# Will this change to a Trainium2 kernel pass its check?

The kernel runs 4 model parts in a row (moonenc, mixerb, ret350, qwenmoe) on the 8 cores of one Trainium2 chip. It is written with Tile and Bass and kept as a source tree under src/, which a build step joins into one file. The check builds it, runs it in the instruction-level simulator with the race detector on, and compares the outputs with a reference. The source before the change passes.

## The change

~~~diff
--- a/src/schedule.py
+++ b/src/schedule.py
@@ -53,7 +53,8 @@
     todo = steps(k, ins, outs)
     for stage in STAGES:
         arena.enter(stage)
-        k.stream.pump(stage)
-        for step in todo.get(stage, ()):
-            step()
+        with tc.nc.named_scope(stage):
+            for step in todo.get(stage, ()):
+                step()
+            k.stream.pump(stage)
 
~~~

## Review

The diff moves k.stream.pump(stage) from before the steps of a stage to after them, inside a named_scope. In src/schedule.py, what are STAGES, which steps run in each stage, and what does arena.enter precede?

~~~text
$ cat -n src/schedule.py | sed -n '1,62p'
1	from src.common import consts, rank0
2	from src.common.arena import Arena, Buf
3	from src.common.base import BF16
4	from src.common.kernel import Kernel
5	from src.common.stream import Stream
6	from src.mixerb import channel_mlp, norm, plan as mixer_plan, start as mixer_start, token_mix
7	from src.moonenc import attention, mlp, out_proj, plan as moon_plan, qkv, start as moon_start
8	from src.qwenmoe import attention as qwen_attention, out_proj as qwen_out, plan as qwen_plan, qkv as qwen_qkv, start as qwen_start
9	from src.ret350 import mlp as ret_mlp, out_proj as ret_out, plan as ret_plan, qkvg, retention, start as ret_start
10	STAGES = ["setup", *moon_plan.STAGES, *mixer_plan.STAGES, *ret_plan.STAGES, *qwen_plan.STAGES, "end"]
11	SHARDS = ret_plan.SHARDS | qwen_plan.SHARDS
12	def hand_over_bufs():
13	    return [
14	        Buf("y0", (80, 416), BF16, "mx.norm", "mx.tok"),
15	        Buf("y1", (80, 768), BF16, "mx.chan", "rt.core"),
16	        Buf("y2", (64, 1024), BF16, "rt.mlp", "qw.attn"),
17	        Buf("y0all", (80, 8, 416), BF16, "mx.tok", "mx.chan"),
18	        Buf("y1all", (80, 8, 768), BF16, "rt.core", "rt.out"),
19	        Buf("y2all", (64, 8, 1024), BF16, "qw.attn", "qw.out"),
20	    ]
21	def steps(k, ins, outs):
22	    nc = k.nc
23	    store = lambda i, first, blocks: rank0.store_rows(k, outs[i], k.buf(f"y{i}all")[:], k.buf(f"y{i}")[:], first, blocks)
24	    def setup():
25	        pid = nc.sync.partition_id()
26	        consts.make(k)
27	        moon_start.load_rows(k, pid)
28	        mixer_start.load_rows(k, pid)
29	        moon_start.pads(k)
30	        moon_start.widen(k)
31	    out = {"setup": [setup]}
32	    for i in range(2):
33	        for s, f in (("qkv", qkv.emit), ("attn", attention.emit), ("out", out_proj.emit), ("mlp", mlp.emit)):
34	            out[f"m{i}.{s}"] = [lambda f=f, i=i: f(k, i)]
35	    out["m1.qkv"] += [lambda: ret_start.tables(k), lambda: ret_start.fade(k), lambda: mixer_start.reorder(k)]
36	    out["mx.norm"] = [lambda: nc.scalar.copy(k.buf("y0")[:], k.buf("m.x")[:]), lambda: norm.emit(k)]
37	    out["mx.tok"] = [lambda: token_mix.emit(k), lambda: store(0, 0, 5)]
38	    out["mx.chan"] = [lambda: channel_mlp.emit(k)]
39	    out["rt.qkvg"] = [lambda: qkvg.emit(k)]
40	    out["rt.core"] = [lambda: retention.emit(k), lambda: store(1, 0, 5), lambda: qwen_start.emit(k)]
41	    out["rt.out"] = [lambda: ret_out.emit(k)]
42	    out["rt.mlp"] = [lambda: ret_mlp.emit(k)]
43	    out["qw.qkv"] = [lambda: qwen_qkv.emit(k)]
44	    out["qw.attn"] = [lambda: qwen_attention.emit(k), lambda: store(2, 128, 4)]
45	    out["qw.out"] = [lambda: qwen_out.emit(k)]
46	    return out
47	def run(tc, stack, ins, outs):
48	    bufs = consts.bufs("setup", "end") + hand_over_bufs()
49	    bufs += moon_plan.bufs() + mixer_plan.bufs() + ret_plan.bufs() + qwen_plan.bufs()
50	    loads = moon_plan.loads(ins) + mixer_plan.loads(ins) + ret_plan.loads(ins) + qwen_plan.loads(ins)
51	    arena = Arena(tc, stack, bufs, STAGES)
52	    k = Kernel(tc, ins, outs, arena, Stream(tc.nc, arena, loads))
53	    todo = steps(k, ins, outs)
54	    for stage in STAGES:
55	        arena.enter(stage)
56	        k.stream.pump(stage)
57	        for step in todo.get(stage, ()):
58	            step()
~~~

The result lists STAGES by model and shows that arena.enter precedes the pump and then the steps; line 5 names src.common.stream as the source of Stream. What does pump(stage) issue, and on which queue?

~~~text
$ cat -n src/common/stream.py | sed -n '1,70p'
1	from dataclasses import dataclass
2	@dataclass(frozen=True)
3	class Load:
4	    stage: str
5	    buf: str
6	    index: tuple
7	    src: object
8	class Stream:
9	    def __init__(self, nc, arena, loads):
10	        self.nc, self.arena = nc, arena
11	        self.loads = list(loads)
12	    def pump(self, stage):
13	        for x in self.loads:
14	            if x.stage == stage:
15	                self.nc.sync.dma_start(out=self.arena.get(x.buf)[x.index], in_=x.src)
~~~

Lines 12 to 15 of src/common/stream.py show that pump issues every load of the stage as a dma_start on nc.sync, so a same-stage reader would now precede its load. They do not show whether such a reader exists. Which stage does each Load name, and for which buffer?

~~~text
$ grep -rnE 'Load\(|def loads|\.pump\(|loads\b' src
src/qwenmoe/plan.py:42:def loads(ins):
src/qwenmoe/plan.py:45:    out = [Load(s, "qw.ga16", whole, g("g_a").rearrange("(s p c) -> p s c", s=2, c=KC))]
src/qwenmoe/plan.py:47:        out.append(Load(s, "qw.tables", (slice(None), i), g(n).rearrange("(c p) n -> p c n", p=128)))
src/qwenmoe/plan.py:48:    out += [Load(s, f"qw.w{n}raw", (slice(None), j), g("w_" + n)[Y * j : Y * (j + 1)].rearrange("(p c) n -> p c n", c=KC)) for n in "qkv" for j in range(2)]
src/qwenmoe/plan.py:52:            out.append(Load(s, f"qw.b{n}", (slice(None), slice(None), h), part))
src/qwenmoe/plan.py:54:        Load(s, "qw.bv", whole, g("b_v").unsqueeze(0)),
src/qwenmoe/plan.py:55:        Load("rt.out", "qw.wo", whole, g("w_o").rearrange("(c p) n -> p c n", p=128)),
src/mixerb/plan.py:36:def loads(ins):
src/mixerb/plan.py:41:        Load(s, "mx.gt", whole, g("g_t0").partition_broadcast(ROWS)),
src/mixerb/plan.py:42:        Load(s, "mx.bt", whole, g("b_t0").partition_broadcast(ROWS)),
src/mixerb/plan.py:43:        Load(s, "mx.wtd", whole, g("w_td0").rearrange("(c p) n -> p c n", p=128)),
src/mixerb/plan.py:45:    out += [Load(s, "mx.wtu", (slice(None), m), every_row(g("w_tu0"), m)) for m in range(BLOCKS)]
src/mixerb/plan.py:47:        Load(s, "mx.btu", whole, row(g("b_tu0"))),
src/mixerb/plan.py:48:        Load(s, "mx.gc", whole, cols(g("g_c0"))),
src/mixerb/plan.py:49:        Load(s, "mx.bc", whole, cols(g("b_c0"))),
src/mixerb/plan.py:50:        Load(s, "mx.wup", whole, g("w_c0up").rearrange("(p c) n -> p c n", c=KC)),
src/mixerb/plan.py:51:        Load(s, "mx.bup", whole, row(g("b_c0up"))),
src/mixerb/plan.py:52:        Load(s, "mx.wdown", whole, g("w_c0down").rearrange("(c p) n -> p c n", p=128)),
src/mixerb/plan.py:53:        Load(s, "mx.bdown", whole, row(g("b_c0down"))),
src/schedule.py:50:    loads = moon_plan.loads(ins) + mixer_plan.loads(ins) + ret_plan.loads(ins) + qwen_plan.loads(ins)
src/schedule.py:52:    k = Kernel(tc, ins, outs, arena, Stream(tc.nc, arena, loads))
src/schedule.py:56:        k.stream.pump(stage)
src/ret350/plan.py:52:def loads(ins):
src/ret350/plan.py:59:        Load(s, "rt.decay16", whole, g("log_decay").partition_broadcast(128)),
src/ret350/plan.py:60:        Load(s, "rt.tables", (slice(None), 0), g("cos").rearrange("(c p) n -> p c n", p=128)),
src/ret350/plan.py:61:        Load(s, "rt.tables", (slice(None), 1), g("sin").rearrange("(c p) n -> p c n", p=128)),
src/ret350/plan.py:62:        Load(s, "rt.ga", whole, gain(g("g_a"))),
src/ret350/plan.py:63:        Load(s, "rt.gm", whole, gain(g("g_m"))),
src/ret350/plan.py:64:        Load(s, "rt.wq", whole, rows(g("w_q"), KC)),
src/ret350/plan.py:65:        Load(s, "rt.wk", whole, rows(g("w_k"), KC)),
src/ret350/plan.py:66:        Load(s, "rt.wvg", part(0, HALF), rows(g("w_v"), KC)),
src/ret350/plan.py:67:        Load(s, "rt.wvg", part(HALF, 2 * HALF), rows(g("w_g"), KC)),
src/ret350/plan.py:68:        Load("mx.norm", "rt.wo", whole, rows(g("w_o"), OC)),
src/ret350/plan.py:69:        Load("mx.chan", "rt.wup", whole, rows(g("w_up"), KC)),
src/ret350/plan.py:70:        Load("rt.qkvg", "rt.wdown", whole, g("w_down").rearrange("(c p) n -> p c n", p=128)),
src/common/stream.py:9:    def __init__(self, nc, arena, loads):
src/common/stream.py:11:        self.loads = list(loads)
src/common/stream.py:13:        for x in self.loads:
src/moonenc/plan.py:45:def loads(ins):
src/moonenc/plan.py:53:        out += [Load(s, p + "ga", whole, gain(g("g_a", i)))]
(47 lines in all)
~~~

The result lists the Load entries of src/ret350/plan.py, with the variable s as stage for rt.decay16 and rt.tables and a literal stage for three weights; s is not shown. What is s there, and in which stages do those buffers live?

~~~text
$ cat -n src/ret350/plan.py | sed -n '1,72p'
1	from src.common.arena import Buf
2	from src.common.base import BF16, CORES, F32, I32
3	from src.common.norms import SCRATCH
4	from src.common.stream import Load
5	from src.ret350.config import BLOCKS, HALF, HC, HIDDEN, KC, OC, ROWS, TOKENS, WIDTH
6	STAGES = ["rt.qkvg", "rt.core", "rt.out", "rt.mlp"]
7	HEAD_SHARD, HALF_SHARD = ("core_a", "core_b"), ("core_a", "core_b", "hbm")
8	SHARDS = {
9	    "ret350_w_q": (None, HEAD_SHARD),
10	    "ret350_w_k": (None, HEAD_SHARD),
11	    "ret350_w_v": (None, HALF_SHARD),
12	    "ret350_w_g": (None, HALF_SHARD),
13	    "ret350_log_decay": (HEAD_SHARD,),
14	}
15	def bufs():
16	    return [
17	        Buf("rt.x", (ROWS, WIDTH), F32, "rt.qkvg", "rt.mlp"),
18	        Buf("rt.scratch", (ROWS, SCRATCH), F32, "rt.qkvg", "rt.mlp"),
19	        Buf("rt.junk", (ROWS, WIDTH), BF16, "rt.qkvg", "rt.mlp"),
20	        Buf("rt.hn", (ROWS, WIDTH), BF16, "rt.qkvg", "rt.mlp"),
21	        Buf("rt.ga", (128, KC), BF16, "m1.qkv", "rt.qkvg"),
22	        Buf("rt.gm", (128, KC), BF16, "m1.qkv", "rt.mlp"),
23	        Buf("rt.hTm", (128, 2, 16, KC, 2), BF16, "rt.qkvg", "rt.qkvg"),
24	        Buf("rt.hT", (128, 2, CORES, 16 * KC * 2), BF16, "rt.qkvg", "rt.qkvg"),
25	        Buf("rt.wq", (128, KC, 256), BF16, "m1.qkv", "rt.qkvg"),
26	        Buf("rt.wk", (128, KC, 256), BF16, "m1.qkv", "rt.qkvg"),
27	        Buf("rt.wvg", (128, KC, 2 * HALF), BF16, "m1.qkv", "rt.qkvg"),
28	        Buf("rt.tables", (128, 2, 4, 128), BF16, "m1.qkv", "mx.norm"),
29	        Buf("rt.turns", (128, 2, TOKENS), BF16, "m1.qkv", "rt.qkvg"),
30	        Buf("rt.decay16", (128, 1), BF16, "m1.qkv", "mx.norm"),
31	        Buf("rt.decay", (128, 1), F32, "m1.qkv", "mx.norm"),
32	        Buf("rt.gap", (128, TOKENS), I32, "m1.qkv", "mx.norm"),
33	        Buf("rt.fade", (128, 2, TOKENS), F32, "m1.qkv", "rt.core"),
34	        Buf("rt.qT", (128, 2, TOKENS), BF16, "rt.qkvg", "rt.core"),
35	        Buf("rt.kT", (128, 2, TOKENS), BF16, "rt.qkvg", "rt.core"),
36	        Buf("rt.work", (128, 4, TOKENS), F32, "rt.qkvg", "rt.qkvg"),
37	        Buf("rt.v", (128, BLOCKS, HALF), BF16, "rt.qkvg", "rt.core"),
38	        Buf("rt.th", (128, HALF), F32, "rt.qkvg", "rt.qkvg"),
39	        Buf("rt.sg", (128, BLOCKS, HALF), BF16, "rt.qkvg", "rt.core"),
40	        Buf("rt.sgall", (ROWS, CORES, HALF), BF16, "rt.qkvg", "rt.out"),
41	        Buf("rt.pT", (128, BLOCKS, TOKENS), BF16, "rt.core", "rt.core"),
42	        Buf("rt.mix", (128, BLOCKS, HALF), BF16, "rt.core", "rt.core"),
43	        Buf("rt.mixall", (ROWS, CORES, HALF), BF16, "rt.core", "rt.out"),
44	        Buf("rt.y", (ROWS, CORES * HALF), BF16, "rt.out", "rt.out"),
45	        Buf("rt.yT", (128, OC, ROWS), BF16, "rt.out", "rt.out"),
46	        Buf("rt.wo", (128, OC, WIDTH), BF16, "mx.norm", "rt.out"),
47	        Buf("rt.wup", (128, KC, HIDDEN), BF16, "mx.chan", "rt.mlp"),
48	        Buf("rt.hT2", (128, KC, ROWS), BF16, "rt.mlp", "rt.mlp"),
49	        Buf("rt.hidT", (128, HC, ROWS), BF16, "rt.mlp", "rt.mlp"),
50	        Buf("rt.wdown", (128, HC, WIDTH), BF16, "rt.qkvg", "rt.mlp"),
51	    ]
52	def loads(ins):
53	    g = lambda name: ins["ret350_" + name]
54	    whole = (slice(None),)
55	    rows, gain = (lambda w, c: w.rearrange("(p c) n -> p c n", c=c)), (lambda v: v.rearrange("(p c) -> p c", c=KC))
56	    part = lambda a, b: (slice(None), slice(None), slice(a, b))
57	    s = "m1.qkv"
58	    return [
59	        Load(s, "rt.decay16", whole, g("log_decay").partition_broadcast(128)),
60	        Load(s, "rt.tables", (slice(None), 0), g("cos").rearrange("(c p) n -> p c n", p=128)),
61	        Load(s, "rt.tables", (slice(None), 1), g("sin").rearrange("(c p) n -> p c n", p=128)),
62	        Load(s, "rt.ga", whole, gain(g("g_a"))),
63	        Load(s, "rt.gm", whole, gain(g("g_m"))),
64	        Load(s, "rt.wq", whole, rows(g("w_q"), KC)),
65	        Load(s, "rt.wk", whole, rows(g("w_k"), KC)),
66	        Load(s, "rt.wvg", part(0, HALF), rows(g("w_v"), KC)),
67	        Load(s, "rt.wvg", part(HALF, 2 * HALF), rows(g("w_g"), KC)),
68	        Load("mx.norm", "rt.wo", whole, rows(g("w_o"), OC)),
69	        Load("mx.chan", "rt.wup", whole, rows(g("w_up"), KC)),
70	        Load("rt.qkvg", "rt.wdown", whole, g("w_down").rearrange("(c p) n -> p c n", p=128)),
71	    ]
~~~

Line 57 of src/ret350/plan.py shows s as m1.qkv, and lines 28 and 30 start rt.tables and rt.decay16 in that stage. Line 35 of src/schedule.py runs ret_start.tables and ret_start.fade in m1.qkv too; which instructions there read these buffers, and on which engine?

~~~text
$ cat -n src/ret350/start.py | sed -n '1,45p'
1	from src.common.base import ACT, ALU, BF16
2	from src.ret350.config import TOKENS
3	def tables(k):
4	    nc = k.nc
5	    for i in range(2):
6	        ps = k.bank(7 - i, (128, 4, 128), BF16)
7	        for c in range(4):
8	            nc.tensor.transpose(ps[:, c, :], k.buf("rt.tables")[:, i, c, :], k.buf("ident")[:])
9	        nc.vector.tensor_copy(k.buf("rt.turns")[:, i, :], ps[:].rearrange("p c t -> p (c t)"))
10	def fade(k):
11	    nc = k.nc
12	    nc.vector.tensor_copy(k.buf("rt.decay")[:], k.buf("rt.decay16")[:])
13	    for h in range(2):
14	        gap, out = k.buf("rt.gap"), k.buf("rt.fade")[:, h, :]
15	        place = dict(pattern=[[1, TOKENS]], base=-h, channel_multiplier=-2)
16	        nc.gpsimd.iota(gap[:], **place)
17	        nc.vector.tensor_scalar(out, gap[:], 0.0, None, op0=ALU.max)
18	        nc.scalar.activation(out, out, ACT.Exp, scale=k.buf("rt.decay")[:])
19	        nc.gpsimd.affine_select(out=out, in_=out, compare_op=ALU.is_ge, fill=0.0, **place)
~~~

Lines 12 to 15 of src/common/stream.py fetch each destination with arena.get, and line 55 of src/schedule.py calls arena.enter first. How does the arena allocate and release a buffer: as Tile tiles with tracked reads and writes, or as raw memory?

~~~text
$ grep -rnE . src/common/arena.py
1:from dataclasses import dataclass
2:from src.common.base import PSUM, nbytes
3:SBUF_BYTES = 205 * 1024
4:BANK_BYTES = 2048
5:BANKS = 8
6:ALIGN = 64
7:@dataclass(frozen=True)
8:class Buf:
9:    name: str
10:    shape: tuple
11:    dtype: object
12:    first: str
13:    last: str
14:    @property
15:    def size(self):
16:        n = nbytes(self.dtype)
17:        for d in self.shape[1:]:
18:            n *= d
19:        return -(-n // ALIGN) * ALIGN
20:def solve(bufs, stages):
21:    at = {s: i for i, s in enumerate(stages)}
22:    placed, offsets = [], {}
23:    for b in sorted(bufs, key=lambda b: (-b.size, at[b.first])):
24:        assert b.name not in offsets and at[b.first] <= at[b.last], b
25:        taken = sorted((o, o + p.size) for o, p in placed if at[p.first] <= at[b.last] and at[b.first] <= at[p.last])
26:        offset = 0
27:        for low, high in taken:
28:            if offset + b.size <= low:
29:                break
30:            offset = max(offset, high)
31:        placed.append((offset, b))
32:        offsets[b.name] = offset
33:    return offsets, max(o + p.size for o, p in placed)
34:class Arena:
35:    def __init__(self, tc, stack, bufs, stages):
36:        self.bufs = {b.name: b for b in bufs}
37:        self.stages = stages
38:        self.offsets, self.used = solve(bufs, stages)
39:        assert self.used <= SBUF_BYTES, f"the plan needs {self.used} of {SBUF_BYTES} bytes"
40:        self.sbuf = stack.enter_context(tc.tile_pool(name="arena", bufs=1))
(56 lines in all)
~~~

Lines 8 and 12 of src/ret350/start.py read rt.tables on nc.tensor and rt.decay16 on nc.vector in m1.qkv. Lines 34 to 40 of src/common/arena.py show a Tile pool named arena, but not the release. How do enter and get create tiles, and do they write anything first?

~~~text
$ cat -n src/common/arena.py | sed -n '38,60p'
38	        self.offsets, self.used = solve(bufs, stages)
39	        assert self.used <= SBUF_BYTES, f"the plan needs {self.used} of {SBUF_BYTES} bytes"
40	        self.sbuf = stack.enter_context(tc.tile_pool(name="arena", bufs=1))
41	        self.psum = stack.enter_context(tc.tile_pool(name="banks", bufs=1, space=PSUM))
42	        self.stage = stages[0]
43	        self.live, self.count = {}, 0
44	    def enter(self, stage):
45	        self.stage = stage
46	    def get(self, name):
47	        b, at = self.bufs[name], self.stages.index
48	        assert at(b.first) <= at(self.stage) <= at(b.last), f"{name} used in {self.stage}, planned {b.first}..{b.last}"
49	        if name not in self.live:
50	            tag = name.replace(".", "_")
51	            self.live[name] = self.sbuf.tile(list(b.shape), b.dtype, name=tag, tag=tag, offset=self.offsets[name])
52	        return self.live[name]
53	    def bank(self, first, shape, dtype):
54	        self.count += 1
55	        tag = f"bank{first}_{self.count}"
56	        return self.psum.tile(list(shape), dtype, name=tag, tag=tag, offset=first * BANK_BYTES)
~~~

Lines 44 to 52 of src/common/arena.py show that get makes a tile at a fixed offset on first use, writing nothing, and that enter sets only the stage. A read would thus create the tile. What does the library do with a tile read before any write: reject it at build, or report it in simulation?

~~~text
$ grep -rnE '(?i)uninit|unwritten|never written|before (any |it is )?writ|not written|without (a )?writ|read.before.write|no writer|stale' lib/concourse
(library or docs, not printed)
~~~

The lines printed show bookkeeping matches in tile_scheduler.py and tile_autobufs.py, among others, but not the rule on a read with no earlier write. What do the pages in docs say on unwritten SBUF reads, their detection and where a tile is released?

~~~text
$ grep -rnE '(?i)uninit|unwritten|never written|no prior|before it is written|poison|garbage|NaN|release[ds]?\b' docs
(library or docs, not printed)
~~~

The docs grep pointed to programming-models/02-tile.md lines 246, 278 and 281, on releases and on waits inside one pool; the other lines did not settle unwritten reads. What dependency does Tile give a read issued before the tile's write, and does any pass listed there reject it?

~~~text
$ cat -n docs/trainium-docs/programming-models/02-tile.md | sed -n '234,290p'
(library or docs, not printed)
~~~

The page showed RAW, WAR and WAW tracking from an access history, and its lines named no pass that rejects a read ahead of the write. The earlier lib grep named bass_interp.py as a file under lib/concourse. Does that file show how the simulator marks and treats SBUF bytes without a write?

~~~text
$ grep -rnE '(?i)nan\b|initiali[sz]ed|last wrote|potentially conflicting|another tensor|memset_|owner|fill\(' lib/concourse/bass_interp.py
(library or docs, not printed)
~~~

Line 4568 of lib/concourse/bass_interp.py showed that the simulator's memory keeps an initialized mark, but not what a read without it does. Which lines of the library state that rule for reads, and does a build-time test in Tile precede it?

~~~text
$ grep -rnE 'mark_initialized|(reads?|reading|access)[^.]{0,40}(initiali[sz]ed|no one wrote|nothing wrote|nobody wrote|has not been written|no write)|(raise|assert|Error\().{0,60}(no writer|read before|initiali[sz]ed)' lib/concourse
(library or docs, not printed)
~~~

The grep showed a stub for the initialized mark at line 919 of bass_interp_rust.pyi, no rule for unmarked reads and no build-time test among its lines, so where detection happens stays open. Lines 8 and 12 of src/ret350/start.py decide the hazard by themselves: does the check report the early reads of rt.tables and rt.decay16?

## Verdict

1. The change puts k.stream.pump(stage) after the steps of its stage (src/schedule.py:54-58) and adds a named_scope. src/common/stream.py:12-15 issues the stage's loads there with nc.sync.dma_start.
2. src/ret350/plan.py:57-61 loads rt.decay16 and both halves of rt.tables in m1.qkv, where lines 28 and 30 begin their lives.
3. src/schedule.py:35 also runs ret_start.tables and ret_start.fade in m1.qkv. src/ret350/start.py:8 transposes rt.tables on nc.tensor; line 12 copies rt.decay16 on nc.vector.
4. Before, the loads were issued first, so Tile's access history gave those reads a RAW dependency on them. Now the reads come first and the loads have only a WAR dependency on them, the wrong order.
5. src/common/arena.py:46-52 creates the tile on the first get, without a write, at a planned offset. The read meets bytes that are unwritten or an earlier tensor's. This risk weighs most and likely fires.
6. Cycle of waits: the new WAR order follows program order, and the lines read show no backward wait; likely no deadlock, though slot allocation was not read.
7. Open: the lines that report an unmarked read, in the build or the simulator, were not found. An initialized mark exists (bass_interp.py:4568), so a bad read is likelier than NaN or wrong values. Apart from rt.out for qw.wo, the stages of the mixer, qwen and moonenc loads were not read and can only add failures.

Forecast: bad read.

## The check

~~~text
tile_stack_moonenc_mixerb_ret350_qwenmoe.py: 40 modules, 1042 lines
E   concourse.bass_interp.WorkerFailure: Worker process crashed during simulation: 1 (exit code 1), 2 (exit code 1), 3 (exit code 1), 4 (exit code 1), 5 (exit code 1), 6 (exit code 1), 7 (exit code 1), 8 (exit code 1)
E   Worker 1 raised RuntimeError: Attempt to read data for sbuf tensor rt_decay16_634 (id: 67) accessed memory that's potentially conflicting with
E     - m0_pT_289 (debug: Some(OpDebugInfo(OpDebugInfoData { op_name: None, tensorizer_id: None, filename: Some("tile_stack_moonenc_mixerb_ret350_qwenmoe.py"), lineno: Some(65), bass_funcname: Some("common_arena__Arena.get"), kernel_name: Some("test_tile_stack_moonenc_mixerb_ret350_qwenmoe:timed_kernel/m0.attn"), 
E    [len(self.mem_ids) = 157]
E   caused by RuntimeError: in instruction I-635: OpDebugInfo(OpDebugInfoData { op_name: None, tensorizer_id: None, filename: Some("tile_stack_moonenc_mixerb_ret350_qwenmoe.py"), lineno: Some(966), bass_funcname: Some("ret350_start__fade"), kernel_name: Some("test_tile_stack_moonenc_mixerb_ret350_qwenmoe:timed_kernel/m1.qkv"), 
E   (The other workers' errors are in this exception's `raised`, and on stderr.)
1 failed
~~~

## Finding the cause

The check reported the early read of rt_decay16_634 in ret350_start__fade, on bytes last written through m0_pT_289. Which stage do the moonenc loads at src/moonenc/plan.py:45 carry?

~~~text
$ cat -n src/moonenc/plan.py | sed -n '1,72p'
1	from src.common.arena import Buf
2	from src.common.base import BF16, CORES, F32
3	from src.common.norms import SCRATCH
4	from src.common.stream import Load
5	from src.common.tokens import BLOCK, BLOCKS, ROWS
6	from src.moonenc.config import HC, HEAD, HEADS, HIDDEN, KC, KP, LAYERS, PAD, PAIRS, TURNED, VPAD, WIDTH
7	PARTS = ("qkv", "attn", "out", "mlp")
8	STAGES = [f"m{i}.{s}" for i in range(LAYERS) for s in PARTS]
9	def bufs():
10	    out = [
11	        Buf("m.x", (ROWS, WIDTH), F32, "setup", "mx.tok"),
12	        Buf("m.x16", (ROWS, WIDTH), BF16, "setup", "m0.qkv"),
13	        Buf("m.cos", (ROWS, TURNED // 2), BF16, "setup", "m1.qkv"),
14	        Buf("m.sin", (ROWS, TURNED // 2), BF16, "setup", "m1.qkv"),
15	    ]
16	    for i in range(LAYERS):
17	        p = f"m{i}."
18	        start = "setup"
19	        out += [
20	            Buf(p + "wqkv", (KP, 3, KC, WIDTH), BF16, start, p + "qkv"),
21	            Buf(p + "wo", (KP, KC, WIDTH), BF16, start, p + "out"),
22	            Buf(p + "wup", (KP + 1, KC, HIDDEN), BF16, start, p + "mlp"),
23	            Buf(p + "wdown", (128, HC, WIDTH), BF16, start, p + "mlp"),
24	            Buf(p + "bdown", (1, WIDTH), BF16, start, p + "mlp"),
25	            Buf(p + "ga", (KP, KC), BF16, start, p + "qkv"),
26	            Buf(p + "gm", (KP, KC), BF16, start, p + "mlp"),
27	            Buf(p + "scratch", (ROWS, SCRATCH), F32, start, p + "mlp"),
28	            Buf(p + "hn", (ROWS, WIDTH), BF16, p + "qkv", p + "mlp"),
29	            Buf(p + "hT", (KP + 1, KC, ROWS), BF16, "setup", p + "mlp"),
30	            Buf(p + "qk", (ROWS, 2, HEADS, PAD), BF16, "setup", p + "attn"),
31	            Buf(p + "v", (ROWS, HEADS, VPAD), BF16, "setup", p + "attn"),
32	            Buf(p + "turn", (ROWS, 4, HEADS, TURNED // 2), F32, p + "qkv", p + "qkv"),
33	            Buf(p + "kT", (128, BLOCK, PAIRS, BLOCKS), BF16, p + "qkv", p + "attn"),
34	            Buf(p + "qT", (128, PAIRS, ROWS), BF16, p + "qkv", p + "attn"),
35	            Buf(p + "kTall", (128, CORES * BLOCK, PAIRS, BLOCKS), BF16, p + "qkv", p + "attn"),
36	            Buf(p + "vall", (128, BLOCKS, HEADS, VPAD), BF16, p + "qkv", p + "attn"),
37	            Buf(p + "qmT", (128, PAIRS, ROWS), BF16, p + "attn", p + "attn"),
38	            Buf(p + "pT", (128, HEADS, BLOCKS, ROWS), BF16, p + "attn", p + "attn"),
39	            Buf(p + "sum", (ROWS, HEADS), F32, p + "attn", p + "attn"),
40	            Buf(p + "mix", (ROWS, WIDTH), BF16, p + "attn", p + "out"),
41	            Buf(p + "mixT", (KP, KC, ROWS), BF16, p + "out", p + "out"),
42	            Buf(p + "hidT", (128, HC, ROWS), BF16, p + "mlp", p + "mlp"),
43	        ]
44	    return out
45	def loads(ins):
46	    g = lambda name, i: ins["moonenc_" + name][i]
47	    rows = lambda w: w.rearrange("(p c) n -> p c n", c=KC)
48	    gain = lambda v: v.rearrange("(p c) -> p c", c=KC)
49	    whole = (slice(None),)
50	    out = []
51	    for i in range(LAYERS):
52	        p, s = f"m{i}.", "setup"
53	        out += [Load(s, p + "ga", whole, gain(g("g_a", i)))]
54	        out += [Load(s, p + "wqkv", (slice(None), j), rows(g(n, i))) for j, n in enumerate(("w_q", "w_k", "w_v"))]
55	        out += [
56	            Load(s, p + "wo", whole, rows(g("w_o", i))),
57	            Load(s, p + "gm", whole, gain(g("g_m", i))),
58	            Load(s, p + "wup", (slice(0, KP),), rows(g("w_up", i))),
59	            Load(s, p + "wup", (slice(KP, KP + 1), KC - 1), g("b_up", i).unsqueeze(0)),
60	            Load(s, p + "wdown", whole, g("w_down", i).rearrange("(c p) n -> p c n", p=128)),
61	            Load(s, p + "bdown", whole, g("b_down", i).unsqueeze(0)),
62	        ]
63	    return out
~~~

The grep of Load entries left the variable s of src/mixerb/plan.py:36-53 unread, and line 35 of src/schedule.py runs mixer_start.reorder in m1.qkv. What stage is s there, and which buffers does that stage begin?

~~~text
$ cat -n src/mixerb/plan.py | sed -n '1,56p'
1	from src.common.arena import Buf
2	from src.common.base import BF16, F32
3	from src.common.norms import SCRATCH
4	from src.common.stream import Load
5	from src.common.tokens import BLOCKS, ROWS, every_row
6	from src.mixerb.config import C_HID, HC, KC, PER_CORE, T_HID, TC, TOKENS, WIDTH
7	STAGES = ["mx.norm", "mx.tok", "mx.chan"]
8	def bufs():
9	    return [
10	        Buf("mx.x", (ROWS, WIDTH), F32, "mx.norm", "mx.chan"),
11	        Buf("mx.gt", (ROWS, WIDTH), BF16, "setup", "mx.norm"),
12	        Buf("mx.bt", (ROWS, WIDTH), BF16, "setup", "mx.norm"),
13	        Buf("mx.h", (ROWS, WIDTH), F32, "mx.norm", "mx.norm"),
14	        Buf("mx.h16", (ROWS, WIDTH), BF16, "mx.norm", "mx.tok"),
15	        Buf("mx.scratch", (ROWS, SCRATCH), F32, "mx.norm", "mx.chan"),
16	        Buf("mx.hch", (128, BLOCKS, PER_CORE), BF16, "mx.norm", "mx.tok"),
17	        Buf("mx.wtu", (128, BLOCKS, T_HID), BF16, "setup", "mx.tok"),
18	        Buf("mx.btu", (1, T_HID), BF16, "setup", "mx.tok"),
19	        Buf("mx.wtd", (128, TC, TOKENS), BF16, "setup", "mx.norm"),
20	        Buf("mx.wtdp", (128, TC, 8, ROWS), BF16, "setup", "mx.tok"),
21	        Buf("mx.btd16", (ROWS, 1), BF16, "setup", "mx.norm"),
22	        Buf("mx.btd", (ROWS, 1), F32, "setup", "mx.chan"),
23	        Buf("mx.thidT", (128, TC, PER_CORE), BF16, "mx.tok", "mx.tok"),
24	        Buf("mx.tm", (ROWS, 8, PER_CORE), BF16, "mx.tok", "mx.chan"),
25	        Buf("mx.tmall", (ROWS, 8, PER_CORE), BF16, "mx.tok", "mx.chan"),
26	        Buf("mx.gc", (128, KC), BF16, "setup", "mx.chan"),
27	        Buf("mx.bc", (128, KC), BF16, "setup", "mx.chan"),
28	        Buf("mx.hn", (ROWS, WIDTH), BF16, "mx.chan", "mx.chan"),
29	        Buf("mx.hT", (128, KC, ROWS), BF16, "mx.chan", "mx.chan"),
30	        Buf("mx.wup", (128, KC, C_HID), BF16, "setup", "mx.chan"),
31	        Buf("mx.bup", (1, C_HID), BF16, "setup", "mx.chan"),
32	        Buf("mx.wdown", (128, HC, WIDTH), BF16, "setup", "mx.chan"),
33	        Buf("mx.bdown", (1, WIDTH), BF16, "setup", "mx.chan"),
34	        Buf("mx.hidT", (128, HC, ROWS), BF16, "mx.chan", "mx.chan"),
35	    ]
36	def loads(ins):
37	    g = lambda name: ins["mixerb_" + name]
38	    whole, s = (slice(None),), "setup"
39	    row, cols = (lambda v: v.unsqueeze(0)), (lambda v: v.rearrange("(p c) -> p c", c=KC))
40	    out = [
41	        Load(s, "mx.gt", whole, g("g_t0").partition_broadcast(ROWS)),
42	        Load(s, "mx.bt", whole, g("b_t0").partition_broadcast(ROWS)),
43	        Load(s, "mx.wtd", whole, g("w_td0").rearrange("(c p) n -> p c n", p=128)),
44	    ]
45	    out += [Load(s, "mx.wtu", (slice(None), m), every_row(g("w_tu0"), m)) for m in range(BLOCKS)]
46	    return out + [
47	        Load(s, "mx.btu", whole, row(g("b_tu0"))),
48	        Load(s, "mx.gc", whole, cols(g("g_c0"))),
49	        Load(s, "mx.bc", whole, cols(g("b_c0"))),
50	        Load(s, "mx.wup", whole, g("w_c0up").rearrange("(p c) n -> p c n", c=KC)),
51	        Load(s, "mx.bup", whole, row(g("b_c0up"))),
52	        Load(s, "mx.wdown", whole, g("w_c0down").rearrange("(c p) n -> p c n", p=128)),
53	        Load(s, "mx.bdown", whole, row(g("b_c0down"))),
54	    ]
~~~

The grep of Load entries showed variable s in src/qwenmoe/plan.py:42-55 without its value, and line 40 of src/schedule.py runs qwen_start.emit in rt.core. What stage is s there, and when do the loaded buffers begin?

~~~text
$ cat -n src/qwenmoe/plan.py | sed -n '1,60p'
1	from src.common.arena import Buf
2	from src.common.base import BF16, CORES, F32
3	from src.common.norms import SCRATCH
4	from src.common.stream import Load
5	from src.qwenmoe.config import BLOCKS, COLS, HEADS, KC, OC, ROWS, TOKENS, WIDTH, Y
6	STAGES = ["qw.qkv", "qw.attn", "qw.out"]
7	SHARD = ("core_a", "core_b", "hbm")
8	SHARDS = {f"qwenmoe_w_{n}": (None, SHARD) for n in "qkvo"} | {f"qwenmoe_b_{n}": (SHARD,) for n in "qkv"}
9	LOAD, FOLD = "rt.qkvg", "rt.core"
10	def bufs():
11	    out = [Buf(f"qw.w{n}raw", (128, 2, KC, COLS), BF16, LOAD, FOLD) for n in "qkv"]
12	    out += [Buf(f"qw.w{n}", (128, KC, COLS), BF16, FOLD, "qw.qkv") for n in "qkv"]
13	    out += [Buf(f"qw.b{n}", (1, 2, HEADS, 64), BF16, LOAD, "qw.qkv") for n in "qk"] + [Buf("qw.bv", (1, COLS), BF16, LOAD, "qw.qkv")]
14	    return out + [
15	        Buf("qw.ga16", (128, 2, KC), BF16, LOAD, FOLD),
16	        Buf("qw.ga", (128, 2, KC), F32, LOAD, FOLD),
17	        Buf("qw.fold", (128, COLS), F32, FOLD, FOLD),
18	        Buf("qw.wo", (128, OC, COLS), BF16, "rt.out", "qw.out"),
19	        Buf("qw.tables", (128, 2, 2, 64), BF16, LOAD, FOLD),
20	        Buf("qw.turns", (128, 2, TOKENS), BF16, FOLD, "qw.qkv"),
21	        Buf("qw.mask", (128, 128), BF16, FOLD, "qw.attn"),
22	        Buf("qw.scratch", (ROWS, SCRATCH), F32, "qw.qkv", "qw.qkv"),
23	        Buf("qw.x2", (ROWS, WIDTH), BF16, "qw.qkv", "qw.qkv"),
24	        Buf("qw.xcols", (128, BLOCKS, COLS), BF16, "qw.qkv", "qw.out"),
25	        Buf("qw.junk", (ROWS, Y), BF16, "qw.qkv", "qw.qkv"),
26	        Buf("qw.hn", (ROWS, Y), BF16, "qw.qkv", "qw.qkv"),
27	        Buf("qw.hTm", (128, ROWS, KC), BF16, "qw.qkv", "qw.qkv"),
28	        Buf("qw.hT", (128, CORES * ROWS, KC), BF16, "qw.qkv", "qw.qkv"),
29	        Buf("qw.work", (128, 4, TOKENS), F32, "qw.qkv", "qw.qkv"),
30	        Buf("qw.qT", (128, 2, TOKENS), BF16, "qw.qkv", "qw.attn"),
31	        Buf("qw.kT", (128, 2, TOKENS), BF16, "qw.qkv", "qw.attn"),
32	        Buf("qw.v", (128, 2, COLS), BF16, "qw.qkv", "qw.attn"),
33	        Buf("qw.max", (128, 8), F32, "qw.attn", "qw.attn"),
34	        Buf("qw.sum", (128, 8), F32, "qw.attn", "qw.attn"),
35	        Buf("qw.p", (128, HEADS, 2, TOKENS), BF16, "qw.attn", "qw.attn"),
36	        Buf("qw.pT", (128, HEADS, 3, 128), BF16, "qw.attn", "qw.attn"),
37	        Buf("qw.mixT", (128, HEADS, TOKENS), BF16, "qw.attn", "qw.out"),
38	        Buf("qw.mixall", (128, CORES, HEADS, TOKENS), BF16, "qw.attn", "qw.out"),
39	        Buf("qw.y", (128, BLOCKS, COLS), BF16, "qw.out", "qw.out"),
40	        Buf("qw.yall", (128, CORES, BLOCKS, COLS), BF16, "qw.out", "end"),
41	    ]
42	def loads(ins):
43	    g = lambda name: ins["qwenmoe_" + name]
44	    whole, s = (slice(None),), LOAD
45	    out = [Load(s, "qw.ga16", whole, g("g_a").rearrange("(s p c) -> p s c", s=2, c=KC))]
46	    for i, n in enumerate(("cos", "sin")):
47	        out.append(Load(s, "qw.tables", (slice(None), i), g(n).rearrange("(c p) n -> p c n", p=128)))
48	    out += [Load(s, f"qw.w{n}raw", (slice(None), j), g("w_" + n)[Y * j : Y * (j + 1)].rearrange("(p c) n -> p c n", c=KC)) for n in "qkv" for j in range(2)]
49	    for n in "qk":
50	        for h in range(HEADS):
51	            part = g("b_" + n)[128 * h : 128 * (h + 1)].rearrange("(o s d) -> o s d", o=1, s=2)
52	            out.append(Load(s, f"qw.b{n}", (slice(None), slice(None), h), part))
53	    return out + [
54	        Load(s, "qw.bv", whole, g("b_v").unsqueeze(0)),
55	        Load("rt.out", "qw.wo", whole, g("w_o").rearrange("(c p) n -> p c n", p=128)),
56	    ]
~~~

The plans give setup for the moonenc and mixer loads, and rt.qkvg with a fold in rt.core for most qwen loads. Line 59 of src/moonenc/plan.py fills one row of wup in setup, where src/schedule.py:27-30 runs moon_start.load_rows, mixer_start.load_rows, pads and widen. Do the moonenc steps touch any loaded buffer?

~~~text
$ cat -n src/moonenc/start.py | sed -n '1,40p'
1	from src.common.tokens import own_rows
2	from src.moonenc.config import HEAD, KP, LAYERS, PAD, VPAD
3	def load_rows(k, pid):
4	    for name, src in (("m.x16", "moonenc_x"), ("m.cos", "moonenc_cos"), ("m.sin", "moonenc_sin")):
5	        for rows, part in own_rows(k.ins[src], pid):
6	            k.nc.sync.dma_start(out=k.buf(name)[rows], in_=part)
7	def pads(k):
8	    for i in range(LAYERS):
9	        p = f"m{i}."
10	        k.nc.gpsimd.memset(k.buf(p + "qk")[:], 0.0)
11	        k.nc.gpsimd.memset(k.buf(p + "qk")[:, 1, :, HEAD : HEAD + 1], 1.0)
12	        k.nc.gpsimd.memset(k.buf(p + "v")[:, :, HEAD:VPAD], 1.0)
13	        k.nc.gpsimd.memset(k.buf(p + "hT")[96 : KP + 1], 1.0)
14	def widen(k):
15	    k.nc.vector.tensor_copy(k.buf("m.x")[:], k.buf("m.x16")[:])
~~~

Lines 11 to 33 of src/mixerb/plan.py begin the loaded mixer buffers in setup, and src/schedule.py:28 and 35 run mixer_start.load_rows in setup and mixer_start.reorder in m1.qkv. Which buffers do these steps read or write?

~~~text
$ cat -n src/mixerb/start.py | sed -n '1,40p'
1	from src.common.base import CORES
2	from src.common.tokens import PLACES, block_rows, own_rows
3	def load_rows(k, pid):
4	    for rows, part in own_rows(k.ins["mixerb_b_td0"].unsqueeze(1), pid):
5	        k.nc.sync.dma_start(out=k.buf("mx.btd16")[rows], in_=part)
6	def reorder(k):
7	    nc = k.nc
8	    nc.vector.tensor_copy(k.buf("mx.btd")[:], k.buf("mx.btd16")[:])
9	    src, dst = k.buf("mx.wtd"), k.buf("mx.wtdp")
10	    for m, (token, count, step, first) in enumerate(PLACES):
11	        part = src[:, :, token : token + CORES * count].rearrange("p c (r a h) -> h p c r a", r=CORES, h=step)[first]
12	        nc.gpsimd.tensor_copy(dst[:, :, :, block_rows(m)], part)
~~~

Lines 27 to 30, 35 and 40 of src/schedule.py place the start steps, and the plan prints showed where their buffers begin. Where does src use the rt buffers that are loaded in m1.qkv, and in which of those uses does the stage equal the loading stage?

~~~text
$ grep -rnE '"rt\.(decay16|decay|tables|turns|gap|fade|ga|gm|wq|wk|wvg|wo|wup|wdown)"' src
src/ret350/start.py:8:            nc.tensor.transpose(ps[:, c, :], k.buf("rt.tables")[:, i, c, :], k.buf("ident")[:])
src/ret350/start.py:9:        nc.vector.tensor_copy(k.buf("rt.turns")[:, i, :], ps[:].rearrange("p c t -> p (c t)"))
src/ret350/start.py:12:    nc.vector.tensor_copy(k.buf("rt.decay")[:], k.buf("rt.decay16")[:])
src/ret350/start.py:14:        gap, out = k.buf("rt.gap"), k.buf("rt.fade")[:, h, :]
src/ret350/start.py:18:        nc.scalar.activation(out, out, ACT.Exp, scale=k.buf("rt.decay")[:])
src/ret350/mlp.py:13:    gained(nc, hT[:], ps[:], k.buf("rt.gm")[:])
src/ret350/mlp.py:14:    up = k.buf("rt.wup")
src/ret350/mlp.py:24:        accumulate(nc, ps[:], [(hidT[:, m, :], k.buf("rt.wdown")[:, m, cols]) for m in range(HC)])
src/ret350/plan.py:21:        Buf("rt.ga", (128, KC), BF16, "m1.qkv", "rt.qkvg"),
src/ret350/plan.py:22:        Buf("rt.gm", (128, KC), BF16, "m1.qkv", "rt.mlp"),
src/ret350/plan.py:25:        Buf("rt.wq", (128, KC, 256), BF16, "m1.qkv", "rt.qkvg"),
src/ret350/plan.py:26:        Buf("rt.wk", (128, KC, 256), BF16, "m1.qkv", "rt.qkvg"),
src/ret350/plan.py:27:        Buf("rt.wvg", (128, KC, 2 * HALF), BF16, "m1.qkv", "rt.qkvg"),
src/ret350/plan.py:28:        Buf("rt.tables", (128, 2, 4, 128), BF16, "m1.qkv", "mx.norm"),
src/ret350/plan.py:29:        Buf("rt.turns", (128, 2, TOKENS), BF16, "m1.qkv", "rt.qkvg"),
src/ret350/plan.py:30:        Buf("rt.decay16", (128, 1), BF16, "m1.qkv", "mx.norm"),
src/ret350/plan.py:31:        Buf("rt.decay", (128, 1), F32, "m1.qkv", "mx.norm"),
src/ret350/plan.py:32:        Buf("rt.gap", (128, TOKENS), I32, "m1.qkv", "mx.norm"),
src/ret350/plan.py:33:        Buf("rt.fade", (128, 2, TOKENS), F32, "m1.qkv", "rt.core"),
src/ret350/plan.py:46:        Buf("rt.wo", (128, OC, WIDTH), BF16, "mx.norm", "rt.out"),
src/ret350/plan.py:47:        Buf("rt.wup", (128, KC, HIDDEN), BF16, "mx.chan", "rt.mlp"),
src/ret350/plan.py:50:        Buf("rt.wdown", (128, HC, WIDTH), BF16, "rt.qkvg", "rt.mlp"),
src/ret350/plan.py:59:        Load(s, "rt.decay16", whole, g("log_decay").partition_broadcast(128)),
src/ret350/plan.py:60:        Load(s, "rt.tables", (slice(None), 0), g("cos").rearrange("(c p) n -> p c n", p=128)),
src/ret350/plan.py:61:        Load(s, "rt.tables", (slice(None), 1), g("sin").rearrange("(c p) n -> p c n", p=128)),
src/ret350/plan.py:62:        Load(s, "rt.ga", whole, gain(g("g_a"))),
src/ret350/plan.py:63:        Load(s, "rt.gm", whole, gain(g("g_m"))),
src/ret350/plan.py:64:        Load(s, "rt.wq", whole, rows(g("w_q"), KC)),
src/ret350/plan.py:65:        Load(s, "rt.wk", whole, rows(g("w_k"), KC)),
src/ret350/plan.py:66:        Load(s, "rt.wvg", part(0, HALF), rows(g("w_v"), KC)),
src/ret350/plan.py:67:        Load(s, "rt.wvg", part(HALF, 2 * HALF), rows(g("w_g"), KC)),
src/ret350/plan.py:68:        Load("mx.norm", "rt.wo", whole, rows(g("w_o"), OC)),
src/ret350/plan.py:69:        Load("mx.chan", "rt.wup", whole, rows(g("w_up"), KC)),
src/ret350/plan.py:70:        Load("rt.qkvg", "rt.wdown", whole, g("w_down").rearrange("(c p) n -> p c n", p=128)),
src/ret350/out_proj.py:33:        accumulate(nc, ps[:], [(yT[:, c, :], k.buf("rt.wo")[:, c, cols]) for c in range(OC)])
src/ret350/retention.py:13:        fade = k.buf("rt.fade")[:, u % 2, 0 : TOKENS - first]
src/ret350/qkvg.py:17:    mine, gain = k.buf("rt.hTm"), k.buf("rt.ga")[:].unsqueeze(2).unsqueeze(3).to_broadcast([128, KC, 2, 16])
src/ret350/qkvg.py:27:    cos, sin = k.buf("rt.turns")[:, 0, :], k.buf("rt.turns")[:, 1, :]
src/ret350/qkvg.py:38:        accumulate(nc, ps[:], [(tokens[:, 128 * b : 128 * (b + 1), c, h], k.buf("rt.wvg")[:, c, :]) for c in range(KC)])
~~~

The grep answered that rt.tables and rt.decay16 are read only in src/ret350/start.py:8 and 12, run in their loading stage m1.qkv; the other rt loads have readers in qkvg.py, mlp.py and out_proj.py, except that the listing shows no reader of rt.wq and rt.wk. Does a run pass with both steps one stage after the load, inside the planned lives?

The message names a read of rt_decay16_634 in ret350_start__fade, stage m1.qkv, on bytes that conflict with m0_pT_289. src/ret350/start.py:12 makes that read, and src/schedule.py:35 puts fade and tables in m1.qkv. src/ret350/plan.py:57-61 loads rt.decay16 and rt.tables in the same stage. The change moved k.stream.pump(stage) below the step loop, so arena.get created rt.decay16 for the reader, and the copy found bytes last written through m0.pT, whose planned life is m0.attn (src/moonenc/plan.py:38). The load comes afterwards in program order. The transposes of rt.tables at src/ret350/start.py:8 have the same fault. Both loaded buffers, rt.decay and rt.gap are planned until mx.norm, so tables and fade can run in m1.attn, after the pump of m1.qkv.

~~~diff
--- a/src/schedule.py
+++ b/src/schedule.py
@@ -32,7 +32,8 @@
     for i in range(2):
         for s, f in (("qkv", qkv.emit), ("attn", attention.emit), ("out", out_proj.emit), ("mlp", mlp.emit)):
             out[f"m{i}.{s}"] = [lambda f=f, i=i: f(k, i)]
-    out["m1.qkv"] += [lambda: ret_start.tables(k), lambda: ret_start.fade(k), lambda: mixer_start.reorder(k)]
+    out["m1.qkv"] += [lambda: mixer_start.reorder(k)]
+    out["m1.attn"] += [lambda: ret_start.tables(k), lambda: ret_start.fade(k)]
     out["mx.norm"] = [lambda: nc.scalar.copy(k.buf("y0")[:], k.buf("m.x")[:]), lambda: norm.emit(k)]
     out["mx.tok"] = [lambda: token_mix.emit(k), lambda: store(0, 0, 5)]
     out["mx.chan"] = [lambda: channel_mlp.emit(k)]
~~~

The check likely passes: the loads of rt.decay16 and rt.tables then precede their readers, the stage assertion of arena.get holds in m1.attn, and rt.turns and rt.fade are still made before qkvg.py and retention.py read them. The remaining risk is the use of banks 6 and 7 after attention.emit, which was not read.

~~~text
tile_stack_moonenc_mixerb_ret350_qwenmoe.py: 40 modules, 1043 lines
Relative error of output 0 in the simulator: 4.070e-03
Relative error of output 1 in the simulator: 4.966e-03
Relative error of output 2 in the simulator: 7.353e-03
Relative error of output 3 in the simulator: 8.129e-03
1 passed
~~~

## Why

The change moved k.stream.pump(stage) in src/schedule.py below the stage's steps. The loads of rt.decay16 and rt.tables carry stage m1.qkv (src/ret350/plan.py:57-61), and their readers fade and tables in src/ret350/start.py ran as steps of m1.qkv. Thus fade's copy at line 12 came before its load in program order, and the failed run names rt_decay16_634 in ret350_start__fade, on bytes last written through m0_pT_289. Moving both steps to m1.attn, with the late pump and the named_scope kept, passed. The patch moved them together, so the runs do not isolate whether the transposes of rt.tables would have failed by themselves.

Here the version that issued the load of rt.decay16 after fade's read failed, while the source before the change and the patched version, which issued it before that read, passed.

Read before the verdict: src/schedule.py:1-62, src/common/stream.py:1-70, src/ret350/plan.py:1-72, src/ret350/start.py:1-45, src/common/arena.py:38-60, docs/trainium-docs/programming-models/02-tile.md:234-290.
